# Will this change to a Trainium2 kernel pass its check?

The kernel runs 3 model parts in a row (switch, bloom560, glmedge) on the 8 cores of one Trainium2 chip. It is written with Tile and Bass and kept as a source tree under src/, which a build step joins into one file. The check builds it, runs it in the instruction-level simulator with the race detector on, and compares the outputs with a reference. The source before the change passes.

## The change

~~~diff
--- a/src/bloom560/attention.py
+++ b/src/bloom560/attention.py
@@ -1,6 +1,7 @@
 from src.bloom560.qkv import K, Q, TURNED, V, Projection
 from src.common.arena import BF
 from src.common.kernel import ACTF, ALU
+from src.common.warm import warm
 PHASES = ((0, 0), (1, 0), (0, 1), (1, 1))
 SLOTS = 4
 ALL = (slice(0, 128), slice(2, 130))
@@ -130,14 +131,15 @@
     one.project(K)
     one.project(Q)
     one.project(V)
-    beside(phases[0], None, steps={3: one.turn})
+    idle = lambda bank: (lambda: warm(k, bank, 1))
+    beside(phases[0], None, steps={0: idle(7), 1: idle(7), 2: idle(7), 3: one.turn})
     def keys():
         two.project(K, one.ticks[K])
         k.pe.wait(k.nc.sync, k.pe.n)
         loads()
-    beside(phases[1], phases[0], tail=(keys, lambda: two.project(Q, one.ticks[V])))
+    beside(phases[1], phases[0], steps={i: idle(7) for i in range(4)}, tail=(keys, lambda: two.project(Q, one.ticks[V])))
     free = lambda: [(k.act, t["sent", 0])]
-    beside(phases[2], phases[1], steps={1: lambda: two.project(V, free()), 2: two.turn})
+    beside(phases[2], phases[1], steps={0: idle(6), 1: lambda: two.project(V, free()), 2: two.turn})
     beside(phases[3], phases[2])
     beside(None, phases[3])
 
--- a/src/bloom560/sections.py
+++ b/src/bloom560/sections.py
@@ -11,12 +11,12 @@
         k, "bloom_norm",
         pe="ps comb back_in ident z2 vrows wraw2 ba2 wext2 bx2 zeros",
         act="ps y0b mv2 z2t",
-        dve="ps y0b st2 mv2 z2 cols bias2 qa2 qb2 ka2 kb2 v2",
+        dve="y0b st2 mv2 z2 cols bias2 qa2 qb2 ka2 kb2 v2",
     ):
         prepare.biases(k)
         warm(k, 6, 6)
         front.norm(k, *combine.combine(k))
-        finished(k, k.dve, "z2t")
+        finished(k, k.dve, "z2t", "ps")
         prepare.pad(k)
 def attend(k):
     with section(
@@ -39,7 +39,7 @@
         k, "bloom_mlp",
         pe="ps zeros ones brow2 ident y0b got2 wo2 z3 h3t hid2 y1b odd3h " + " ".join(f"wu2_{i} wd2_{i}" for i in range(8)),
         act="ps mv2 shift2 z3 h3t gm2f bm2f hid2 cols y1b r3",
-        dve="ps st2 mv2 shift2 z3 h3t gm2f bm2f y1b junk3 r3 odd3 odd3r odd3h strip3 own3 g3 g3f w3g w3u",
+        dve="st2 mv2 shift2 z3 h3t gm2f bm2f y1b junk3 r3 odd3 odd3r odd3h strip3 own3 g3 g3f w3u",
     ):
         late = load.load_down(k, (6, 7))
         gain = glm_load.load_gain(k)
@@ -57,6 +57,6 @@
         glm_mlp.fold(k, loaded, "up", range(4))
         done = mlp.down(k, gelu, late)
         glm_front.turn(k, *glm_front.round_rows(k, done))
-        finished(k, k.dve, "x4own")
+        finished(k, k.dve, "x4own", "ps", "w3g")
         glm_mlp.fold(k, loaded, "up", range(4, 8))
 
~~~

## Review

The change adds warm calls on banks 7 and 6 inside the attention phases and moves ps and w3g from the dve list to finished in two sections. What do the lines of src/bloom560/attention.py show about bank use and the order of the steps in each phase?

~~~text
$ cat -n src/bloom560/attention.py | sed -n '1,80p'
1	from src.bloom560.qkv import K, Q, TURNED, V, Projection
2	from src.common.arena import BF
3	from src.common.kernel import ACTF, ALU
4	PHASES = ((0, 0), (1, 0), (0, 1), (1, 1))
5	SLOTS = 4
6	ALL = (slice(0, 128), slice(2, 130))
7	OWN = (slice(0, 64), slice(63, 127))
8	SUM = (64, 127)
9	class Phase:
10	    def __init__(self, k, x, t, projections):
11	        self.k, self.x, self.t, self.projections = k, x, t, projections
12	        self.h, self.c = PHASES[x]
13	        self.q, self.key = (k.a.qb2, k.a.kb2) if self.h else (k.a.qa2, k.a.ka2)
14	        self.tiles, self.keys = range(4 * self.c, 4 * self.c + 4), range(4 * self.c + 4)
15	    def wait_for(self, *what):
16	        for projection in self.projections[: self.c + 1]:
17	            for m in what:
18	                for counter, tick in projection.ticks[m]:
19	                    counter.wait(self.k.nc.tensor, tick)
20	    def slot(self):
21	        s = self.t["s1"]
22	        self.t["s1"] += 1
23	        if ("read", s - 2) in self.t:
24	            counter, tick = self.t["read", s - 2]
25	            counter.wait(self.k.nc.tensor, tick)
26	        return s, self.k.a.bank(2 * (s % 2), 2)
27	    def score(self, i):
28	        k, a, nc = self.k, self.k.a, self.k.nc
29	        if i == self.tiles[0]:
30	            self.wait_for(Q, K)
31	        n, (s, out) = 128 * i + 128, self.slot()
32	        for x in range(0, n, 512):
33	            last = nc.tensor.matmul(out[:, x : min(n, x + 512)], self.q[:, 128 * i : 128 * i + 128], self.key[:, x : min(n, x + 512)], start=True, stop=True)
34	        k.pe.wait(nc.vector, k.pe(last))
35	        self.t["read", s] = k.dve, k.dve(nc.vector.tensor_tensor_reduce(
36	            out=out[:, 0:n], in0=out[:, 0:n], in1=a.alibi2[:, self.h, 1024 - n : 1024], scale=-1.0, scalar=3.0e38,
37	            op0=ALU.add, op1=ALU.min, accum_out=a.negm2[:, self.h, i : i + 1],
38	        ))
39	    def terms(self):
40	        a, v, h, dve = self.k.a, self.k.nc.vector, self.h, self.k.dve
41	        own = slice(self.tiles[0], self.tiles[-1] + 1)
42	        dve.wait(v, dve.n)
43	        dve.wait(v, dve(v.tensor_tensor(a.negm2[:, h, own], a.negm2[:, h, own], a.slr2[:, h, own], op=ALU.subtract)))
44	        dve.wait(v, dve(v.tensor_copy(a.cc2[:, h, own, 0], a.negm2[:, h, own])))
45	        self.t["terms", self.x] = dve(v.tensor_tensor(a.cc2[:, h, own, 1], a.negm2[:, h, own], a.cc2[:, h, own, 0], op=ALU.subtract))
46	    def rows(self):
47	        k, a, nc = self.k, self.k.a, self.k.nc
48	        k.dve.wait(nc.tensor, self.t["terms", self.x])
49	        s, out = self.slot()
50	        for i in self.tiles:
51	            last = nc.tensor.matmul(out[0:2, 128 * (i % 4) : 128 * (i % 4) + 128], a.cc2[:, self.h, i, :], a.ident[:], start=True, stop=True)
52	        k.pe.wait(nc.scalar, k.pe(last))
53	        at = 0 if self.h else 64
54	        tick = k.act(nc.scalar.copy(self.q[at : at + 2, 512 * self.c : 512 * self.c + 512], out[0:2, 0:512]))
55	        self.t["read", s] = k.act, tick
56	        self.t["rows", self.x] = tick
57	    def weigh(self, j):
58	        k, a, nc, t, c = self.k, self.k.a, self.k.nc, self.t, self.c
59	        s = t["s2"]
60	        t["s2"] += 1
61	        lo = max(128 * j, 512 * c)
62	        n = 512 * c + 512 - lo
63	        if j == 0:
64	            self.wait_for(TURNED)
65	            k.act.wait(nc.tensor, t["rows", self.x])
66	        if s >= 2:
67	            k.act.wait(nc.tensor, t["exp", s - 2])
68	        out, diagonal = a.bank(4 + s % 2)[:, 0:n], 128 * j >= 512 * c
69	        last = nc.tensor.matmul(out, self.key[:, 128 * j : 128 * j + 128], self.q[:, lo : lo + n], start=True, stop=not diagonal)
70	        if diagonal:
71	            last = nc.tensor.matmul(out[:, 0:128], a.ident[:], a.future[:], start=False, stop=True)
72	        k.pe.wait(nc.scalar, k.pe(last))
73	        if s >= SLOTS:
74	            k.pe.wait(nc.scalar, t["mix", s - SLOTS])
75	        t["exp", s] = k.act(nc.scalar.activation(a.pt2[:, s % SLOTS, 0:n], out, ACTF.Exp, bias=a.slr2[:, self.h, j : j + 1]))
76	        self.t[self.x, j] = s
77	    def mix(self, j):
78	        k, a, nc, t, c = self.k, self.k.a, self.k.nc, self.t, self.c
79	        s, first = t[self.x, j], max(j, 4 * c)
80	        if j == 0 and self.x >= 2:
~~~

Score and rows use banks 0 to 3 through slot, weigh uses banks 4 and 5 (lines 26 and 68); the phase order was not yet shown. Which banks do mix, the projections and the turn use, and when do the steps run in beside?

~~~text
$ cat -n src/bloom560/attention.py | sed -n '77,150p'
77	    def mix(self, j):
78	        k, a, nc, t, c = self.k, self.k.a, self.k.nc, self.t, self.c
79	        s, first = t[self.x, j], max(j, 4 * c)
80	        if j == 0 and self.x >= 2:
81	            k.act.wait(nc.tensor, t["sent", self.x - 2])
82	        k.act.wait(nc.tensor, t["exp", s])
83	        for i in range(first, 4 * c + 4):
84	            out = a.bank(6 + self.x % 2)[:, 128 * (i - 4 * c) : 128 * (i - 4 * c) + 128]
85	            p = a.pt2[:, s % SLOTS, 128 * (i - first) : 128 * (i - first) + 128]
86	            last = nc.tensor.matmul(out, p, a.v2[:, j, ALL[self.h]], start=j == 0 and i == first, stop=i == j, skip_group_check=True)
87	        t["mix", s] = t["mixed", self.x] = k.pe(last)
88	    def finish(self):
89	        k, a, nc, v, dve, bank = self.k, self.k.a, self.k.nc, self.k.nc.vector, self.k.dve, 6 + self.x % 2
90	        out = a.bank(bank).rearrange("p (u e) -> p u e", u=4)
91	        k.pe.wait(v, self.t["mixed", self.x])
92	        dve.wait(v, dve(v.reciprocal(a.rec2[:, 0:4], out[:, :, SUM[self.h]])))
93	        dve.wait(nc.tensor, dve(v.tensor_tensor(a.nat2[:], out[:, :, OWN[self.h]], a.rec2[:, 0:4].unsqueeze(2).broadcast_to([128, 4, 64]), op=ALU.mult)))
94	        turned = a.bank(bank, dtype=BF)[0:64, 0:512]
95	        for u in range(4):
96	            last = nc.tensor.transpose(turned[:, 128 * u : 128 * u + 128], a.nat2[:, u, :], a.ident[:])
97	        k.pe.wait(nc.scalar, k.pe(last))
98	        mix = a.mix2[64 * self.h : 64 * self.h + 64, :, 64 * self.c : 64 * self.c + 64].rearrange("p s (b j) -> p b s j", b=2)
99	        self.t["sent", self.x] = k.act(nc.scalar.copy(mix, turned.rearrange("p (b s j) -> p b s j", b=2, s=8)))
100	def beside(one, two, steps={}, tail=()):
101	    todo = [] if two is None else list(two.keys)
102	    behind = None
103	    for i in range(4):
104	        if one is not None:
105	            one.score(one.tiles[i])
106	        for _ in range(-(-len(todo) // (4 - i))):
107	            j = todo.pop(0)
108	            two.weigh(j)
109	            if behind is not None:
110	                two.mix(behind)
111	            behind = j
112	        if i in steps:
113	            steps[i]()
114	    if one is not None:
115	        one.terms()
116	    if tail:
117	        tail[0]()
118	    if two is not None:
119	        two.mix(behind)
120	    if one is not None:
121	        one.rows()
122	    if tail:
123	        tail[1]()
124	    if two is not None:
125	        two.finish()
126	def attention(k, loads):
127	    t = {"s1": 0, "s2": 0}
128	    one, two = Projection(k, 0, (0, 1, 3, 5)), Projection(k, 1, (3, 1, 6, 6))
129	    phases = [Phase(k, x, t, (one, two)) for x in range(4)]
130	    one.project(K)
131	    one.project(Q)
132	    one.project(V)
133	    beside(phases[0], None, steps={3: one.turn})
134	    def keys():
135	        two.project(K, one.ticks[K])
136	        k.pe.wait(k.nc.sync, k.pe.n)
137	        loads()
138	    beside(phases[1], phases[0], tail=(keys, lambda: two.project(Q, one.ticks[V])))
139	    free = lambda: [(k.act, t["sent", 0])]
140	    beside(phases[2], phases[1], steps={1: lambda: two.project(V, free()), 2: two.turn})
141	    beside(phases[3], phases[2])
142	    beside(None, phases[3])
~~~

Mix and finish use bank 6 plus x modulo 2 (lines 84 and 89), and finish of phase 0 ends with a scalar copy out of bank 6 (line 99). Hazard A: idle(6) in the third beside may overwrite bank 6 before that copy. What does warm write, and does it wait?

~~~text
$ cat -n src/common/warm.py | sed -n '1,30p'
1	def warm(k, bank, n):
2	    for _ in range(n):
3	        k.nc.tensor.matmul(k.a.bank(bank), k.a.zeros[:, 0:128], k.a.zeros[:], start=True, stop=True)
~~~

Warm is a plain matmul without a wait (line 3 of src/common/warm.py), so its order must come from elsewhere. Hazard B: idle(7) may meet a projection bank. Which banks does Projection use in src/bloom560/qkv.py, and which engine counter is stored in ticks for K, Q, V and TURNED?

~~~text
$ cat -n src/bloom560/qkv.py | sed -n '1,80p'
1	from src.bloom560.config import KIN
2	from src.common.arena import BF
3	from src.common.kernel import ACTF, ALU, chain
4	Q, K, V, TURNED = range(4)
5	class Projection:
6	    def __init__(self, k, c, banks):
7	        self.k, self.c, self.banks, self.ticks = k, c, banks, {}
8	    def project(self, m, free=()):
9	        k, a, c, nc, v, s = self.k, self.k.a, self.c, self.k.nc, self.k.nc.vector, self.k.nc.scalar
10	        z = (a.zall2_1 if c else a.zall2_0)[:].rearrange("p r k (b j) -> p k b r j", b=2)
11	        for counter, tick in free:
12	            counter.wait(nc.tensor, tick)
13	        cols, bank, head_a, head_b = slice(512 * c, 512 * c + 512), a.bank(self.banks[m]), slice(0, 64), slice(64, 128)
14	        k.pe.wait(s, k.pe(chain(nc, bank.rearrange("p (b r j) -> p b r j", b=2, r=8), ((a.wqkv2[:, i, m, :], z[:, i, :, :, :]) for i in range(KIN)))))
15	        if m == V:
16	            self.ticks[V] = [(k.act, k.act(s.activation(a.vt2[:, cols], bank, ACTF.Identity, bias=a.bias2[:, 2:3])))]
17	            return
18	        k.pe.wait(v, k.pe.n)
19	        tile_a, tile_b, scale, bias_a = (a.ka2, a.kb2, 1.0, a.bias2[:, 1:2]) if m == K else (a.qa2, a.qb2, 0.125, a.bias2[:, 3:4])
20	        one = k.act(s.activation(tile_a[head_a, cols], bank[head_a, :], ACTF.Identity, bias=bias_a[head_a, :], scale=scale))
21	        two = k.dve(v.tensor_scalar(tile_b[head_b, cols], bank[head_b, :], a.bias2[head_b, m : m + 1], scale, op0=ALU.add, op1=ALU.mult))
22	        self.ticks[m] = [(k.act, one), (k.dve, two)]
23	    def turn(self):
24	        k, a, c, nc = self.k, self.k.a, self.c, self.k.nc
25	        k.act.wait(nc.tensor, self.ticks[V][0][1])
26	        vt = a.bank(self.banks[TURNED], dtype=BF)[:, 0:512]
27	        for i in range(4):
28	            last = nc.tensor.transpose(vt[:, 128 * i : 128 * i + 128], a.vt2[:, 512 * c + 128 * i : 512 * c + 128 * i + 128], a.ident[:])
29	        k.pe.wait(nc.scalar, k.pe(last))
30	        out = a.v2[:, 4 * c : 4 * c + 4, :].rearrange("p i (h e) -> p i h e", h=2)[:, :, :, 0:64]
31	        self.ticks[TURNED] = [(k.act, k.act(nc.scalar.copy(out, vt.rearrange("p (i h e) -> p i h e", i=4, h=2))))]
~~~

Banks: line 4 of qkv.py orders Q, K, V, TURNED, so line 128 of attention.py puts V and TURNED of the second projection on bank 6, and none on 7; ticks hold act and dve counters. Hazard C: ps leaves the dve list in two sections, and w3g with it in the third; finished is given them instead. What do the whole sections in src/bloom560/sections.py show about who touches ps and w3g, and on which engine?

~~~text
$ cat -n src/bloom560/sections.py | sed -n '1,70p'
1	from src.bloom560 import attention, front, load, mlp, outproj, prepare
2	from src.common.norm import LN_EXP
3	from src.common.order import finished, section
4	from src.common.warm import warm
5	from src.glmedge import front as glm_front
6	from src.glmedge import load as glm_load
7	from src.glmedge import mlp as glm_mlp
8	from src.switch import combine
9	def begin(k):
10	    with section(
11	        k, "bloom_norm",
12	        pe="ps comb back_in ident z2 vrows wraw2 ba2 wext2 bx2 zeros",
13	        act="ps y0b mv2 z2t",
14	        dve="ps y0b st2 mv2 z2 cols bias2 qa2 qb2 ka2 kb2 v2",
15	    ):
16	        prepare.biases(k)
17	        warm(k, 6, 6)
18	        front.norm(k, *combine.combine(k))
19	        finished(k, k.dve, "z2t")
20	        prepare.pad(k)
21	def attend(k):
22	    with section(
23	        k, "bloom_attention",
24	        pe="ps ident wqkv2 zall2_0 zall2_1 vt2 qa2 qb2 ka2 kb2 cc2 future pt2 v2 nat2 zeros",
25	        act="ps bias2 qa2 ka2 qb2 vt2 v2 slr2 pt2 mix2",
26	        dve="ps bias2 qb2 kb2 alibi2 negm2 slr2 cc2 rec2 nat2",
27	        pool="strip3 odd3",
28	    ):
29	        glm_front.constants(k)
30	        def loads():
31	            load.load_up(k, (2, 7))
32	            load.load_row_biases(k)
33	            load.load_down(k, range(2, 6))
34	        warm(k, 3, 16)
35	        attention.attention(k, loads)
36	def feed(k):
37	    nc = k.nc
38	    with section(
39	        k, "bloom_mlp",
40	        pe="ps zeros ones brow2 ident y0b got2 wo2 z3 h3t hid2 y1b odd3h " + " ".join(f"wu2_{i} wd2_{i}" for i in range(8)),
41	        act="ps mv2 shift2 z3 h3t gm2f bm2f hid2 cols y1b r3",
42	        dve="ps st2 mv2 shift2 z3 h3t gm2f bm2f y1b junk3 r3 odd3 odd3r odd3h strip3 own3 g3 g3f w3g w3u",
43	    ):
44	        late = load.load_down(k, (6, 7))
45	        gain = glm_load.load_gain(k)
46	        warm(k, 2, 12)
47	        ticks = outproj.project(k)
48	        k.pe.wait(nc.sync, ticks[1])
49	        loaded = glm_load.load_gate_up(k) | {"g": gain}
50	        ready = outproj.norm(k, ticks)
51	        glm_front.own_rows(k)
52	        gelu = mlp.up(k, ready)
53	        k.pe.wait(nc.sync, k.pe.n)
54	        glm_load.load_down(k)
55	        nc.scalar.preload_act_table_set(LN_EXP)
56	        glm_mlp.fold(k, loaded, "gate", range(8))
57	        glm_mlp.fold(k, loaded, "up", range(4))
58	        done = mlp.down(k, gelu, late)
59	        glm_front.turn(k, *glm_front.round_rows(k, done))
60	        finished(k, k.dve, "x4own")
61	        glm_mlp.fold(k, loaded, "up", range(4, 8))
~~~

The sections name ps per engine, and finished takes several names. How do section and finished order the engines?

~~~text
$ cat -n src/common/order.py | sed -n '1,70p'
1	from contextlib import contextmanager
2	class Counter:
3	    def __init__(self, tc, name, engine):
4	        self.sem, self.engine, self.n = tc.alloc_semaphore(name), engine, 0
5	        self.seen = {}
6	    def __call__(self, ins, by=1):
7	        ins.then_inc(self.sem, by)
8	        self.n += by
9	        return self.n
10	    def wait(self, engine, tick):
11	        if tick > self.seen.get(engine, 0):
12	            engine.wait_ge(self.sem, tick)
13	            self.seen[engine] = tick
14	    def reset(self):
15	        self.n, self.seen = 0, {}
16	def finished(k, counter, *names):
17	    k.early.setdefault((counter.sem, counter.n), []).extend(getattr(k.a, x)[:] for x in names)
18	@contextmanager
19	def section(k, name, **uses):
20	    counters = dict(pe=k.pe, act=k.act, dve=k.dve, pool=k.pool)
21	    for c in counters.values():
22	        c.reset()
23	    k.stream.reset()
24	    k.early, done = {}, {}
25	    with k.tc.tile_critical(name=name, done=done):
26	        yield
27	        for which, names in uses.items():
28	            c = counters[which]
29	            assert c.n, (name, which)
30	            done.setdefault((c.sem, c.n), []).extend(getattr(k.a, x)[:] for x in names.split())
31	        for key, tensors in (*k.early.items(), *k.stream.done.items()):
32	            done.setdefault(key, []).extend(tensors)
~~~

Section hands done, a list of tensors per semaphore and count, to tile_critical (lines 25 to 32 of src/common/order.py). A counter wait is a wait_ge on one semaphore, dropped if the engine has already seen the tick (lines 10 to 13). Warm carries no wait, and nothing read yet shows how a missing order is found out. Which lines of lib/concourse describe the race detector, and does it work by order or by time?

~~~text
$ grep -rnE '[Rr]ace.?[Dd]etect|vector.?clock|happens.?before' lib/concourse
(library or docs, not printed)
~~~

The lib grep pointed to race_detector.pyi. By what rule does the stub race_detector.pyi accept two accesses as ordered?

~~~text
$ cat -n lib/concourse/race_detector.pyi | sed -n '1,75p'
(library or docs, not printed)
~~~

The stub race_detector.pyi calls two unordered engines on one PSUM bank and quadrant a race. Hazard C turns on what runs after finished: prepare.pad in bloom_norm and the second up fold in bloom_mlp. What does src/bloom560/prepare.py show about pad and biases: does the vector engine touch ps there?

~~~text
$ cat -n src/bloom560/prepare.py | sed -n '1,60p'
1	from src.bloom560.config import BIG, KIN
2	from src.common import columns
3	from src.common.arena import BF
4	from src.common.kernel import ACTF, ALU
5	def zero(k):
6	    a, g = k.a, k.nc.gpsimd
7	    for tile in (a.gx2, a.bx2):
8	        g.memset(tile[:], 0.0)
9	    return k.pool(g.memset(a.wext2[:, :, 4:6, :], 0.0))
10	def pad(k):
11	    a, v = k.a, k.nc.vector
12	    for tile, rows in ((a.qa2, slice(64, 128)), (a.qb2, slice(0, 64)), (a.ka2, slice(64, 128)), (a.kb2, slice(0, 64))):
13	        tick = k.dve(v.memset(tile[rows, :], 0.0))
14	    k.dve.wait(v, tick)
15	    v.memset(a.ka2[64:66, :], 1.0)
16	    v.memset(a.kb2[0:2, :], 1.0)
17	    k.dve(v.memset(a.v2[:, :, 64::65], 1.0))
18	def alongside(k):
19	    a, g, v, s, pool, dve, act = k.a, k.nc.gpsimd, k.nc.vector, k.nc.scalar, k.pool, k.dve, k.act
20	    ints = a.alibi2[:, 1, :].bitcast(a.counti.dtype)
21	    pool.wait(v, pool(g.iota(ints, pattern=[[1, 1024]], base=-896, channel_multiplier=-1)))
22	    dve.wait(v, dve(v.tensor_scalar_mul(a.alibi2[:, 0, :], ints, a.slope2[:, 0:1])))
23	    yield
24	    scaled = dve(v.tensor_scalar_mul(a.alibi2[:, 1, :], ints, a.slope2[:, 1:2]))
25	    pool.wait(v, pool(g.iota(a.counti[:, 0:8], pattern=[[128, 8]], base=0, channel_multiplier=1)))
26	    for h in range(2):
27	        v.tensor_scalar_mul(a.slr2[:, h, :], a.counti[:, 0:8], a.slope2[:, h : h + 1])
28	    yield
29	    dve.wait(g, scaled)
30	    for h in range(2):
31	        out = a.alibi2[:, h, :]
32	        last = g.affine_select(out=out, in_=out, pattern=[[-1, 1024]], compare_op=ALU.is_ge, fill=-BIG, base=896, channel_multiplier=1)
33	    pool(last)
34	    for f, b in ((a.ga2f, a.ga2), (a.gx2f, a.gx2), (a.gm2f, a.gm2)):
35	        v.tensor_copy(f[:], b[:])
36	    cast = dve(v.tensor_copy(a.bm2f[:], a.bm2[:]))
37	    dve.wait(s, cast)
38	    dve.wait(v, cast)
39	    scaled = None
40	    for t in range(KIN + 1):
41	        if scaled is not None:
42	            act.wait(v, scaled)
43	            out = a.wqkv2[0:43, t - 1, :, :]
44	            dve(v.scalar_tensor_tensor(out, a.wext2[0:43, :, t - 1, :], a.gx2f[0:43, t - 1 : t], out, op0=ALU.mult, op1=ALU.add))
45	        if t < KIN:
46	            scaled = act(s.activation(a.wqkv2[:, t, :, :], a.wraw2[:, :, t, :], ACTF.Copy, scale=a.ga2f[:, t : t + 1]))
47	        yield
48	def biases(k):
49	    nc, a, v, pe, dve = k.nc, k.a, k.nc.vector, k.pe, k.dve
50	    pe.wait(v, pe(columns.turn(k, a.bank(7))))
51	    cols = dve(v.tensor_copy(a.cols[:], a.bank(7).bitcast(BF)[:, 0 : columns.NT]))
52	    dve.wait(nc.tensor, cols)
53	    for m in range(3):
54	        out = a.bank(7)[:, m : m + 1]
55	        for t in range(KIN):
56	            nc.tensor.matmul(out, a.wraw2[:, m, t, :], a.ba2[:, t : t + 1], start=t == 0, stop=False)
57	        for t in range(KIN):
58	            last = nc.tensor.matmul(out, a.wext2[0:43, m, t, :], a.bx2[0:43, t : t + 1], start=False, stop=t == KIN - 1)
59	    pe.wait(v, pe(last))
60	    dve.wait(v, cols)
~~~

In bloom_mlp the up fold of 4 to 7 follows finished (lines 60 and 61 of sections.py). What does fold in src/glmedge/mlp.py read and write, and does it touch w3g or ps in the up case?

~~~text
$ cat -n src/glmedge/mlp.py | sed -n '1,60p'
1	from src.common.kernel import ACTF, ALU
2	from src.glmedge.config import FT, KT
3	BANKS = (0, 1, 2, 7)
4	def fold(k, loaded, name, tiles):
5	    a, v, dve = k.a, k.nc.vector, k.dve
6	    if "g" in loaded:
7	        for ticket in loaded.pop("g"):
8	            v.wait_ge(*ticket)
9	        dve.wait(v, dve(v.tensor_copy(a.g3f[:], a.g3[:])))
10	    for ticket in loaded.pop(name, ()):
11	        v.wait_ge(*ticket)
12	    w = a.w3g if name == "gate" else a.w3u
13	    for t in tiles:
14	        last = v.tensor_scalar_mul(w[:, 0, t, :], w[:, 0, t, :], a.g3f[:, 0, t : t + 1])
15	    dve.wait(v, dve(last))
16	    for t in tiles:
17	        last = v.scalar_tensor_tensor(w[:, 0, t, :], w[:, 1, t, :], a.g3f[:, 1, t : t + 1], w[:, 0, t, :], op0=ALU.mult, op1=ALU.add)
18	    dve(last)
19	def gate_up(k):
20	    nc, a, pe, v, s, dve, act = k.nc, k.a, k.pe, k.nc.vector, k.nc.scalar, k.dve, k.act
21	    hid = a.hid3[:].rearrange("p m t -> p (m t)")
22	    ticks = []
23	    for first, n in ((0, 4), (4, 2)):
24	        for i, w in enumerate((a.w3g, a.w3u)):
25	            for m in range(first, first + n):
26	                out = a.bank(3 + 2 * i + first // 4)[:, 128 * (m % 4) : 128 * (m % 4) + 128]
27	                for t in range(KT):
28	                    last = nc.tensor.matmul(out, w[:, 0, t, 128 * m : 128 * m + 128], a.x4[:, :, t, :], start=t == 0, stop=t == KT - 1)
29	            tick = pe(last)
30	            pe.wait(v if i else s, tick)
31	            lo, hi = 128 * first, 128 * (first + n)
32	            if i == 0:
33	                gate = act(s.activation(a.gate3[:, lo:hi], a.bank(3 + first // 4)[:, 0 : hi - lo], ACTF.Silu))
34	            else:
35	                act.wait(v, gate)
36	                ticks.append(dve(v.tensor_tensor(hid[:, lo:hi], a.gate3[:, lo:hi], a.bank(5 + first // 4)[:, 0 : hi - lo], op=ALU.mult)))
37	    return ticks
38	def down(k, hid):
39	    nc, a, pe = k.nc, k.a, k.pe
40	    for n in range(4):
41	        last = nc.tensor.matmul(a.bank(BANKS[n]), a.own3[0:32, :], a.y1b[0:32, 512 * (n % 2) : 512 * (n % 2) + 512], start=True, stop=False)
42	    for n in range(4):
43	        for m in range(FT):
44	            k.dve.wait(nc.tensor, hid[m // 4])
45	            last = nc.tensor.matmul(a.bank(BANKS[n]), a.hid3[:, m, :], a.wd3[:, m, 512 * n : 512 * n + 512], start=False, stop=m == FT - 1)
46	        eng, c, copy = (nc.vector, k.dve, nc.vector.tensor_copy) if n % 2 else (nc.scalar, k.act, nc.scalar.copy)
47	        pe.wait(eng, pe(last))
48	        c(copy(a.part3[:, 2 * n : 2 * n + 2, :].rearrange("p s f -> p (s f)"), a.bank(BANKS[n])))
49	def add_up(k):
50	    nc, a, pe = k.nc, k.a, k.pe
51	    out = a.bank(3)[:, 0:256]
52	    for r in range(8):
53	        last = nc.tensor.matmul(out, a.ident[:], a.parts3[:, r, :], start=r == 0, stop=r == 7)
54	    pe.wait(nc.scalar, pe(last))
55	    k.act(nc.scalar.copy(a.y2b[:], out))
~~~

Neither prepare.pad (lines 10 to 17) nor fold (lines 4 to 18) touches ps; up uses w3u. The bloom_norm section runs front.norm before finished (lines 18 and 19 of sections.py). Which banks does src/bloom560/front.py use, and does a counted vector tick follow the last ps read there?

~~~text
$ cat -n src/bloom560/front.py | sed -n '1,60p'
1	from src.bloom560.config import EPS, KIN
2	from src.common.arena import BF
3	from src.common.kernel import ACTF, ALU
4	def norm(k, first, rest):
5	    nc, a, v, s, dve, act = k.nc, k.a, k.nc.vector, k.nc.scalar, k.dve, k.act
6	    first[0].wait(v, first[1])
7	    one = dve(v.bn_stats(out=a.st2[:, 0, :], in_=a.y0b[:, 0:256]))
8	    rest[0].wait(v, rest[1])
9	    v.bn_stats(out=a.st2[:, 1, :], in_=a.y0b[:, 256:768])
10	    dve.wait(v, one)
11	    dve.wait(v, dve(v.tensor_copy(a.st2[:, 2, :], a.st2[:, 0, :])))
12	    dve.wait(s, dve(v.bn_aggr(out=a.mv2[:], in_=a.st2[:, 0:3, :])))
13	    act.wait(s, act(s.activation(a.mv2[:, 1:2], a.mv2[:, 1:2], ACTF.Ln, bias=EPS)))
14	    act.wait(v, act(s.activation(a.mv2[:, 1:2], a.mv2[:, 1:2], ACTF.Exp, scale=-0.5)))
15	    dve.wait(nc.tensor, dve(v.tensor_scalar(a.z2[:], a.y0b[:], a.mv2[:, 0:1], a.mv2[:, 1:2], op0=ALU.subtract, op1=ALU.mult)))
16	    for i, (eng, counter, copy) in enumerate(((s, act, s.copy), (v, dve, v.tensor_copy))):
17	        zt = a.bank(2 + i, dtype=BF)[:, 0:384]
18	        for t in range(3):
19	            last = nc.tensor.transpose(zt[:, 128 * t : 128 * t + 128], a.z2[:, 3 * i + t :: KIN], a.ident[:])
20	        k.pe.wait(eng, k.pe(last))
21	        out = a.z2t[:, :, 3 * i : 3 * i + 3, :].rearrange("p c k j -> p k c j")
22	        counter(copy(out, zt.rearrange("p (k c j) -> p k c j", k=3, c=2)))
~~~

The bloom_mlp section calls glm_front.round_rows and glm_front.turn right before finished (lines 59 and 60 of sections.py). Which engine touches ps and w3g in src/glmedge/front.py, and at what counted tick does it end?

~~~text
$ cat -n src/glmedge/front.py | sed -n '1,75p'
1	import concourse.bass as bass
2	from src.common.kernel import ACTF, ALU
3	from src.common.norm import mean_square
4	from src.bloom560.outproj import HALVES
5	from src.glmedge.config import EPS, KT, R
6	def constants(k):
7	    a, g, v, pool = k.a, k.nc.gpsimd, k.nc.vector, k.pool
8	    pool.wait(g, pool(g.memset(a.strip3[:], 0.0)))
9	    g.affine_select(out=a.strip3[:], in_=a.strip3[:], pattern=[[-2, 240]], compare_op=ALU.not_equal, fill=1.0, base=223, channel_multiplier=1)
10	    pool.wait(g, pool(g.memset(a.odd3[:], 0.0)))
11	    return pool(g.affine_select(out=a.odd3[:], in_=a.odd3[:], pattern=[[-2, 16]], compare_op=ALU.not_equal, fill=1.0, base=-1, channel_multiplier=1))
12	def own_rows(k):
13	    return k.dve(k.nc.vector.tensor_copy(k.a.own3[:], k.a.strip3[:, bass.ds(112 - k.pid * 16, 128)]))
14	def round_rows(k, done):
15	    nc, a, pe, v, s, dve, act = k.nc, k.a, k.pe, k.nc.vector, k.nc.scalar, k.dve, k.act
16	    (lo, mid), (_, hi) = HALVES
17	    pe.wait(v, done[0])
18	    one = dve(v.tensor_copy(a.y1b[:, lo:mid], a.ps[:, lo:mid]))
19	    dve.wait(v, one)
20	    dve(mean_square(nc, v, a.junk3[:], a.y1b[:, lo:mid], R, a.r3[:, 0:1]))
21	    pe.wait(s, done[1])
22	    two = act(s.copy(a.y1b[:, mid:hi], a.ps[:, mid:hi]))
23	    act.wait(v, two)
24	    dve.wait(v, dve.n)
25	    dve.wait(v, dve(mean_square(nc, v, a.junk3[:], a.y1b[:, mid:hi], R, a.r3[:, 1:2])))
26	    dve.wait(s, dve(v.tensor_scalar(a.r3[:, 0:1], a.r3[:, 0:1], a.r3[:, 1:2], EPS, op0=ALU.add, op1=ALU.add)))
27	    act.wait(s, act(s.activation(a.r3[:, 0:1], a.r3[:, 0:1], ACTF.Ln)))
28	    return one, two, act(s.activation(a.r3[:, 0:1], a.r3[:, 0:1], ACTF.Exp, scale=-0.5))
29	def turn(k, one, two, rstd):
30	    nc, a, pe, v, dve = k.nc, k.a, k.pe, k.nc.vector, k.dve
31	    k.act.wait(v, rstd)
32	    dve.wait(v, dve(v.tensor_scalar_mul(a.odd3r[:], a.odd3[:], a.r3[:, 0:1])))
33	    dve.wait(v, dve(v.tensor_copy(a.odd3h[:, 0, :], a.odd3r[:])))
34	    dve.wait(nc.tensor, dve(v.tensor_tensor(a.odd3h[:, 1, :], a.odd3r[:], a.odd3h[:, 0, :], op=ALU.subtract)))
35	    k.act.wait(nc.tensor, two)
36	    out = a.bank(2)
37	    for t in range(KT):
38	        for term in range(2):
39	            last = nc.tensor.matmul(out[:, 16 * t : 16 * t + 16], a.y1b[0:32, t::KT], a.odd3h[0:32, term, :], start=term == 0, stop=term == 1)
40	    pe.wait(v, pe(last))
41	    dve(v.tensor_copy(a.x4own[:], out[:, 0:128].rearrange("p (k j) -> p k j", k=KT)))
~~~

The last vector bank reads counted before finished are shown: bank 3 at line 22 of front.py, bank 2 at line 41 of glmedge/front.py. The copy of phase 0 out of bank 6 counts as tick sent 0, and warm takes no wait for it. Does the check report a race between the bank 6 warm matmul and the scalar copy of line 99 in attention.py?

## Verdict

1. The change adds warm matmuls to attention phases (bank 7 in the first and second beside, bank 6 at step 0 of the third) and gives Tile ps and w3g at an earlier dve count. warm.py line 3 has no wait.
2. Early done: in bloom_norm the vector reads of ps at prepare.py 51 and front.py 22 are issued before finished; pad (prepare.py 10-17) writes other tiles. In bloom_mlp glmedge/front.py 41 is counted before finished; the later up fold uses w3u and g3f (mlp.py 12-18). The pe and act keys of ps remain. Closed.
3. Bank 7: attention.py 84 and 89 use it for odd phases, and the projections have banks 0, 1, 3, 5, 6. Phase 1 first mixes in the third beside, behind those warms on the same engine. Closed.
4. Bank 6: finish of phase 0 ends with a scalar copy from it, tick sent 0 (line 99). Before, the next write of bank 6 was in two.project(V, free()), behind a wait that covers that tick: at step 1 of the third beside, phase 1's first mix waits for exp 4 (line 82), a later act tick, so the calls for sent 0 there and in mix of phase 2 (line 81) add no wait (order.py 10-13).
5. Now idle(6) runs at step 0, ahead of step 1. In between, score waits for Q and K ticks and a vector read of phase 1; weigh waits for TURNED, rows 1 and exp 2. All were issued before the copy, so none covers sent 0.
6. Tensor write and scalar read of bank 6, partitions 0-63, are unordered; the stub race_detector.pyi calls two unordered engines on one PSUM bank and quadrant a race. Result: data race.

Forecast: data race.

## The check

~~~text
tile_stack_switch_bloom560_glmedge.py: 38 modules, 1522 lines
E   concourse.bass_interp.WorkerRaceCondition: Worker process crashed during simulation: 1 (exit code 1), 2 (exit code 1), 3 (exit code 1), 4 (exit code 1), 5 (exit code 1), 6 (exit code 1), 7 (exit code 1), 8 (exit code 1)
E   Worker 1 raised bass_rust.PsumBankConflict: PSUM bank conflict (core 0): PE WRITE(ps) and the earlier Activation READ(ps) both use PSUM bank 6, partitions 0-31, and nothing orders them: the earlier instruction is Activation instruction #100 and engine PE is only synchronized with Activation instructions through #99. Two engines may not access one 2048-byte PSUM bank within the same 32-partition quadrant at the same time, reads included and whether or not their bytes overlap (here partitions 0-63 on Activation and 0-127 on PE): the bank is one single-ported RAM per partition and the hardware does not arbitrate. On trn2 the NEFF runs to completion and NRT reports TRAINIUM_NC_ERROR_TYPE_PSUM_COLLISION (NRT_EXEC_COMPLETED_WITH_ERR, code 1004), a colliding read can return corrupted data and a colliding Activation or DVE write is mostly dropped; measured for every pairing of a PE write, an Activation read or write and a DVE read or write in one block, clean across quadrants and across banks. Order the two with a semaphore wait, or put them on different banks. (neuron-cc's scheduler fen
E   Prior Instruction I-1948 : ACT TensorCopy wait:S[pe]>=116 out=[dt.bfloat16@timed_kernel/mix2_204_set:[[1024, 64], [32, 2], [128, 8], [1, 32]]] in=[dt.bfloat16@ps_set+6144:[[8192, 64], [1, 512]]]  update:S[act]++1 layer=timed_kernel
E   Current Instruction I-1958 :  PE Matmult out=[dt.float32@ps_set+3072:[[4096, 128], [1, 512]]] in=[dt.bfloat16@timed_kernel/zeros_106_set:[[512, 128], [1, 512]], dt.bfloat16@timed_kernel/zeros_106_set:[[512, 128], [1, 128]]] start_tensor_calc=True stop_tensor_calc=True tile_size=(128, 128) tile_position=(0, 0)  layer=timed_kernel
E   Prior READ AP: PhysicalAccessPattern(ap=[[8192, 64], [1, 512]], offset=6144, dtype=dt.bfloat16, dynamic_ap_info=None, memref='ps', memsetref='ps_set', shape_register=None, bass_ap=None)
E   Current WRITE AP: PhysicalAccessPattern(ap=[[4096, 128], [1, 512]], offset=3072, dtype=dt.float32, dynamic_ap_info=None, memref='ps', memsetref='ps_set', shape_register=None, bass_ap=None)
E   Prior Instruction Traceback:
E     File "test_sim_stack_switch_bloom560_glmedge.py", line 1161, in test_tile_stack_switch_bloom560_glmedge
E       _rtest()
E     File "test_sim_stack_switch_bloom560_glmedge.py", line 867, in test_tile_stack_switch_bloom560_glmedge
E       _ret = tile_stack_switch_bloom560_glmedge_kernel(tc, ins, outs)
E     File "src/main.py:29, in tile_stack_switch_bloom560_glmedge_kernel
E       schedule__run(k)
E     File "src/schedule.py:17, in schedule__run
E       bloom560_sections__attend(k)
E     File "src/bloom560/sections.py:35, in bloom560_sections__attend
E       bloom560_attention__attention(k, loads)
E     File "src/bloom560/attention.py:140, in bloom560_attention__attention
E       bloom560_attention__beside(phases[1], phases[0], steps={i: idle(7) for i in range(4)}, tail=(keys, lambda: two.project(bloom560_qkv__Q, one.ticks[bloom560_qkv__V])))
E     File "src/bloom560/attention.py:126, in bloom560_attention__beside
E       two.finish()
E     File "src/bloom560/attention.py:100, in finish
E       self.t["sent", self.x] = k.act(nc.scalar.copy(mix, turned.rearrange("p (b s j) -> p b s j", b=2, s=8)))
E   Current Instruction Traceback:
E     File "test_sim_stack_switch_bloom560_glmedge.py", line 1161, in test_tile_stack_switch_bloom560_glmedge
E       _rtest()
E     File "test_sim_stack_switch_bloom560_glmedge.py", line 867, in test_tile_stack_switch_bloom560_glmedge
E       _ret = tile_stack_switch_bloom560_glmedge_kernel(tc, ins, outs)
E     File "src/main.py:29, in tile_stack_switch_bloom560_glmedge_kernel
E       schedule__run(k)
E     File "src/schedule.py:17, in schedule__run
E       bloom560_sections__attend(k)
E     File "src/bloom560/sections.py:35, in bloom560_sections__attend
E       bloom560_attention__attention(k, loads)
E     File "src/bloom560/attention.py:142, in bloom560_attention__attention
E       bloom560_attention__beside(phases[2], phases[1], steps={0: idle(6), 1: lambda: two.project(bloom560_qkv__V, free()), 2: two.turn})
E     File "src/bloom560/attention.py:114, in bloom560_attention__beside
E       steps[i]()
E     File "src/bloom560/attention.py:134, in <lambda>
E       idle = lambda bank: (lambda: common_warm__warm(k, bank, 1))
E     File "src/common/warm.py:3, in common_warm__warm
E       k.nc.tensor.matmul(k.a.bank(bank), k.a.zeros[:, 0:128], k.a.zeros[:], start=True, stop=True)
E   (The other workers' errors are in this exception's `raised`, and on stderr.)
1 failed
~~~

## Finding the cause

Yes: PsumBankConflict between the warm matmul on bank 6 and the scalar copy, with PE synchronized through Activation instruction 99 and the copy being 100. The patch moves that warm to bank 7, which phase 1 first mixes into at step 1. Does the changed kernel pass the check then?

The message names PE WRITE(ps) and the earlier Activation READ(ps) on bank 6, partitions 0-31. The read is the scalar copy in Phase.finish of phase 0 (line 100 of the changed attention.py), Activation instruction 100, tick sent 0. The write is the warm matmul (warm.py line 3) that the third beside of the change runs at step 0 through idle(6) (line 142). PE is synchronized with Activation through 99. The first wait on the tensor engine that covers sent 0 stands later: at step 1, phase 1's first mix waits for exp 4, a later act tick, so the calls for sent 0 in two.project(V, free()) and in mix of phase 2 are dropped as already seen. In that beside, phase 1 only weighs key 0 before step 0 and first mixes into bank 7 at step 1, so bank 7 holds no result at step 0 and no other engine's read.

~~~diff
--- a/src/bloom560/attention.py
+++ b/src/bloom560/attention.py
@@ -139,7 +139,7 @@
         loads()
     beside(phases[1], phases[0], steps={i: idle(7) for i in range(4)}, tail=(keys, lambda: two.project(Q, one.ticks[V])))
     free = lambda: [(k.act, t["sent", 0])]
-    beside(phases[2], phases[1], steps={0: idle(6), 1: lambda: two.project(V, free()), 2: two.turn})
+    beside(phases[2], phases[1], steps={0: idle(7), 1: lambda: two.project(V, free()), 2: two.turn})
     beside(phases[3], phases[2])
     beside(None, phases[3])
 
~~~

The check passes: the warm matmul at step 0 of the third beside writes bank 7 before phase 1 mixes into it on the same engine, and bank 6 is left alone until the tick sent 0 has been waited for.

~~~text
tile_stack_switch_bloom560_glmedge.py: 38 modules, 1522 lines
Relative error of output 0 in the simulator: 4.050e-03
Relative error of output 1 in the simulator: 6.750e-03
Relative error of output 2 in the simulator: 8.001e-03
1 passed
~~~

## Why

In src/bloom560/attention.py, finish of phase 0 ends with a scalar copy out of bank 6 of ps, its act tick kept as sent 0. The change put idle(6), a warm matmul without a wait (src/common/warm.py, line 3), at step 0 of the third beside. The first tensor wait covering that copy came at step 1: phase 1's first mix waits for exp 4, a later act tick. The first run raised PsumBankConflict: PE was synchronized with Activation through instruction 99, and the copy was instruction 100. With that single warm moved to bank 7 and the rest kept, the check passed.

In these runs, a bank 6 write after phase 0's finish but ahead of that wait failed; in both passing versions the first bank 6 write after that finish, the second projection's V matmuls, stood behind it.

Read before the verdict: src/bloom560/attention.py:1-80, src/bloom560/attention.py:77-150, src/common/warm.py:1-30, src/bloom560/qkv.py:1-80, src/bloom560/sections.py:1-70, src/common/order.py:1-70, lib/concourse/race_detector.pyi:1-75, src/bloom560/prepare.py:1-60, src/glmedge/mlp.py:1-60, src/bloom560/front.py:1-60, src/glmedge/front.py:1-75.
